# Will this change to a Trainium2 kernel pass its check?

The kernel runs 3 model parts in a row (gte, moonl, ernie) on the 8 cores of one Trainium2 chip. It is written with Tile and Bass and kept as a source tree under src/, which a build step joins into one file. The check builds it, runs it in the instruction-level simulator with the race detector on, and compares the outputs with a reference. The source before the change passes.

## The change

~~~diff
--- a/src/common/exchange.py
+++ b/src/common/exchange.py
@@ -1,12 +1,11 @@
 ALL = [list(range(8))]
-def send(tc, pieces, out):
-    with tc.collective(replica_groups=ALL, shared_outs=[out], sems=1) as cc:
-        total = 0
-        for dst, src, form, pattern in pieces:
-            total += cc.remote_dma_broadcast_einops(dst, src, remote_sem=cc.sems[0], **{form: pattern})
-        cc.wait_inc(cc.sems[0], total, acquire=[out])
-def gather(tc, out, mine):
-    send(tc, [(out, mine, "repeat", "R p f -> S p R f")], out)
-def scatter(tc, out, mine):
-    send(tc, [(out, mine, "rearrange", "R p S f -> S p R f")], out)
+def opened(tc, landing, sems):
+    return tc.collective(replica_groups=ALL, shared_outs=landing, sems=sems)
+def send(cc, sem, out, mine, form, pattern):
+    n = cc.remote_dma_broadcast_einops(out, mine, remote_sem=cc.sems[sem], **{form: pattern})
+    cc.wait_inc(cc.sems[sem], n, acquire=[out])
+def gather(cc, sem, out, mine):
+    send(cc, sem, out, mine, "repeat", "R p f -> S p R f")
+def scatter(cc, sem, out, mine):
+    send(cc, sem, out, mine, "rearrange", "R p S f -> S p R f")
 
--- a/src/moonl/plan.py
+++ b/src/moonl/plan.py
@@ -11,14 +11,14 @@
     p.up = a.at("w1", 22016, "moonl_up", [128, 8, 352])
     p.down = a.at("w1", 27648, "moonl_down", [128, 3, 1024])
     p.wo = a.at("w0", 0, "moonl_wo", [128, 8, 1024])
-    p.cs = a.at("act", 35840, "moonl_cs", [128, 2, 4, 16])
-    p.cs8 = a.at("act", 36096, "moonl_cs8", [128, 2, 4, 128])
-    p.cos = a.at("act", 38144, "moonl_cos", [128, 512])
-    p.sin = a.at("act", 39168, "moonl_sin", [128, 512])
-    p.own_cs = a.at("act", 40192, "moonl_own_cs", [64, 2, 16])
-    p.own_cs4 = a.at("act", 40256, "moonl_own_cs4", [64, 2, 64])
-    p.own_cos = a.at("act", 40512, "moonl_own_cos", [64, 64])
-    p.own_sin = a.at("act", 40640, "moonl_own_sin", [64, 64])
+    p.cs = a.at("act", 38400, "moonl_cs", [128, 2, 4, 16])
+    p.cs8 = a.at("act", 38656, "moonl_cs8", [128, 2, 4, 128])
+    p.cos = a.at("act", 40704, "moonl_cos", [128, 512])
+    p.sin = a.at("act", 41728, "moonl_sin", [128, 512])
+    p.own_cs = a.at("act", 42752, "moonl_own_cs", [64, 2, 16])
+    p.own_cs4 = a.at("act", 42816, "moonl_own_cs4", [64, 2, 64])
+    p.own_cos = a.at("act", 43072, "moonl_own_cos", [64, 64])
+    p.own_sin = a.at("act", 43200, "moonl_own_sin", [64, 64])
     p.sq = a.at("act", 22336, "moonl_sq", [128, 8, 64])
     p.r = a.at("act", 23360, "moonl_r", [128, 64], F32)
     p.h = a.at("act", 23616, "moonl_h", [128, 8, 64])
--- a/src/schedule.py
+++ b/src/schedule.py
@@ -25,8 +25,12 @@
 def run(tc, ins, outs):
     nc = tc.nc
     a, s = Arena(nc), sems.alloc(tc)
-    c, g = consts.place(a), gte_plan.place(a)
-    y0_dram = nc.dram_tensor("y0_gathered", [8, 80, 768], BF)
+    c, g, m, e = consts.place(a), gte_plan.place(a), moonl_plan.place(a), ernie_plan.place(a)
+    y0_dram, y1_dram = nc.dram_tensor("y0_gathered", [8, 80, 768], BF), nc.dram_tensor("y1_gathered", [8, 64, 1024], BF)
+    landing = [t[:] for t in (*g.mix, g.x1_all, g.y_all, y0_dram, m.h_all, m.lk_all, m.mix, m.h2_all, m.y_all, y1_dram, e.x_all, e.z_all, e.y_all)]
+    with tc.manual_schedule(), exchange.opened(tc, landing, 14) as cc:
+        program(tc, nc, ins, outs, cc, a, s, c, g, m, e, y0_dram, y1_dram)
+def program(tc, nc, ins, outs, cc, a, s, c, g, m, e, y0_dram, y1_dram):
     pid = nc.sync.partition_id()
     gte_rows.run(tc, nc, c, g, a, s, ins, nc.vector.partition_id())
     consts.build(nc, c)
@@ -34,59 +38,56 @@
     gte_mix.load_weights(nc, g, ins)
     gte_ffn.load_weights(nc, g, ins)
     gte_project.run(tc, nc, c, g, a, s)
+    moonl_load.load_weights(nc, m, ins)
+    moonl_load.load_ffn_weights(nc, m, ins)
+    ernie_load.load_angles(nc, e, ins)
     consts.vector_columns(nc, c, a.bank_bf(7))
     gte_attend.run(nc, c, g, a)
-    exchange.send(tc, [(g.mix[i][:], g.mix_send[i][:], "rearrange", "R p S i -> S p R i") for i in range(1)], g.mix[0][:])
-    exchange.send(tc, [(g.mix[1][:], g.mix_send[1][:], "rearrange", "R p S i -> S p R i")], g.mix[1][:])
+    for i in range(2):
+        exchange.scatter(cc, i, g.mix[i][:], g.mix_send[i][:])
     gte_mix.run(nc, c, g, a)
-    exchange.gather(tc, g.x1_all[:], g.x1[:].rearrange("p m r -> p (m r)"))
+    exchange.gather(cc, 2, g.x1_all[:], g.x1[:].rearrange("p m r -> p (m r)"))
+    moonl_load.load_mix_weights(nc, m, ins)
+    moonl_load.load_angles(nc, m, ins, pid)
     gte_ffn.run(nc, g, a)
-    exchange.scatter(tc, g.y_all[:], g.y_send[:])
-    gte_finish.run(nc, c, g, a)
-    gte_finish.rows(nc, c, g, a)
-    exchange.send(tc, [(y0_dram[:], g.y0_rows[:], "repeat", "R p f -> S R p f")], y0_dram[:])
-    gte_finish.store(nc, y0_dram, outs[0])
-    m = moonl_plan.place(a)
-    y1_dram = nc.dram_tensor("y1_gathered", [8, 64, 1024], BF)
-    moonl_load.load_angles(nc, m, ins, pid)
-    moonl_load.load_weights(nc, m, ins)
-    moonl_load.load_mix_weights(nc, m, ins)
-    moonl_load.load_ffn_weights(nc, m, ins)
+    exchange.scatter(cc, 3, g.y_all[:], g.y_send[:])
     moonl_load.pack(nc, m)
     moonl_load.spread_angles(nc, m)
     moonl_load.turn_angles(nc, c, m, a)
     nc.gpsimd.memset(m.lk[:], 0.0)
+    gte_finish.run(nc, c, g, a)
     moonl_enter.normed(nc, c, m, a, g.y0)
-    exchange.gather(tc, m.h_all[:], m.h[:].rearrange("p k i -> p (k i)"))
+    exchange.gather(cc, 4, m.h_all[:], m.h[:].rearrange("p k i -> p (k i)"))
     moonl_enter.latents(nc, c, m, a)
-    exchange.send(tc, [(m.lk_all[:].rearrange("p k (r i) -> p k r i", r=8), m.lk[:], "repeat", "R p k i -> S p k R i")], m.lk_all[:])
+    exchange.send(cc, 5, m.lk_all[:].rearrange("p k (r i) -> p k r i", r=8), m.lk[:], "repeat", "R p k i -> S p k R i")
+    gte_finish.rows(nc, c, g, a)
+    exchange.send(cc, 6, y0_dram[:], g.y0_rows[:], "repeat", "R p f -> S R p f")
+    ernie_load.load_weights(nc, e, ins)
+    ernie_load.load_ffn_weights(nc, e, ins)
     moonl_project.run(nc, m, a)
     moonl_attend.run(nc, c, m, a)
-    exchange.scatter(tc, m.mix[:], m.mix_send[:])
-    moonl_mix.run(nc, c, m, a, g.y0)
-    exchange.gather(tc, m.h2_all[:], m.h2[:].rearrange("p k i -> p (k i)"))
-    moonl_ffn.run(nc, m, a)
-    exchange.scatter(tc, m.y_all[:], m.y_send[:])
-    moonl_finish.run(nc, c, m, a)
-    moonl_finish.rows(nc, c, m, a)
-    exchange.send(tc, [(y1_dram[:], m.y1_rows[:], "repeat", "R p f -> S R p f")], y1_dram[:])
-    nc.sync.dma_start(out=outs[1][:].rearrange("(r p) f -> r p f", r=8), in_=y1_dram[:])
-    e = ernie_plan.place(a)
-    ernie_load.load_angles(nc, e, ins)
-    ernie_load.load_weights(nc, e, ins)
-    ernie_load.load_ffn_weights(nc, e, ins)
+    exchange.scatter(cc, 7, m.mix[:], m.mix_send[:])
+    gte_finish.store(nc, y0_dram, outs[0])
     ernie_load.load_values(nc, e, ins)
     ernie_load.build_turn(nc, c, e, a.bank_bf(7))
+    moonl_mix.run(nc, c, m, a, g.y0)
+    exchange.gather(cc, 8, m.h2_all[:], m.h2[:].rearrange("p k i -> p (k i)"))
+    moonl_ffn.run(nc, m, a)
+    exchange.scatter(cc, 9, m.y_all[:], m.y_send[:])
     ernie_load.turn_keys(nc, c, e, a, ins)
+    moonl_finish.run(nc, c, m, a)
     ernie_enter.slices(nc, e, m.y1)
-    exchange.scatter(tc, e.x_all[:], e.x_send[:])
+    exchange.scatter(cc, 10, e.x_all[:], e.x_send[:])
+    moonl_finish.rows(nc, c, m, a)
     ernie_enter.normed(nc, c, e, a)
     ernie_enter.project(nc, c, e, a)
+    exchange.send(cc, 11, y1_dram[:], m.y1_rows[:], "repeat", "R p f -> S R p f")
     ernie_attend.run(nc, c, e, a)
     ernie_mix.part(nc, c, e, a)
-    exchange.gather(tc, e.z_all[:], e.z_part[:])
+    exchange.gather(cc, 12, e.z_all[:], e.z_part[:])
+    nc.sync.dma_start(out=outs[1][:].rearrange("(r p) f -> r p f", r=8), in_=y1_dram[:])
     ernie_mix.normed(nc, c, e, a)
     ernie_ffn.run(nc, e, a)
-    exchange.gather(tc, e.y_all[:], e.y_part[:])
+    exchange.gather(cc, 13, e.y_all[:], e.y_part[:])
     ernie_finish.run(nc, c, e, a, outs[2])
 
~~~

## Review

The diff opens one collective with 14 semaphores around the whole program, enters tc.manual_schedule, moves moonl_cs and its neighbours up by 2560 in "act", and reorders loads. Where does each tile in the "act" region lie, according to every placement line in src/?

~~~text
$ grep -rnE 'a\.at\("act"' src
src/gte/plan.py:28:    p.pt = [a.at("act", 3200 * i, f"gte_pt{i}", [128, 5, 320]) for i in range(3)]
src/gte/plan.py:29:    p.diag = [a.at("act", 17792 + 640 * i, f"gte_diag{i}", [128, 320]) for i in range(3)]
src/gte/plan.py:30:    p.negm = a.at("act", 19712, "gte_negm", [128, 16], F32)
src/gte/plan.py:31:    p.rec = a.at("act", 19776, "gte_rec", [64, 320], F32)
src/gte/plan.py:32:    p.mix_send = [a.at("act", 21056, "gte_mix_send0", [128, 8, 40]), a.at("act", 21696, "gte_mix_send1", [64, 8, 40])]
src/gte/plan.py:34:    p.zb = a.at("act", 22336, "gte_zb", [128, 6, 80])
src/gte/plan.py:35:    p.c = a.at("act", 23296, "gte_c", [128, 6, 80], F32)
src/gte/plan.py:36:    p.sq = a.at("act", 25216, "gte_sq", [128, 6, 80])
src/gte/plan.py:37:    p.r = a.at("act", 26176, "gte_r", [128, 80], F32)
src/gte/plan.py:38:    p.n = a.at("act", 26496, "gte_n", [128, 6, 80], F32)
src/gte/plan.py:39:    p.x1 = a.at("act", 28416, "gte_x1", [128, 6, 80])
src/gte/plan.py:40:    p.y0 = a.at("act", 29376, "gte_y0", [128, 6, 80])
src/gte/plan.py:41:    p.y0_rows = a.at("act", 30336, "gte_y0_rows", [80, 768])
src/gte/plan.py:43:    p.act = [a.at("act", 31872 + 1280 * i, f"gte_act{i}", [128, 320], F32) for i in range(2)]
src/gte/plan.py:44:    p.hid = a.at("act", 34432, "gte_hid", [128, 3, 640])
src/gte/plan.py:45:    p.y_send = a.at("act", 0, "gte_y_send", [128, 8, 480])
src/ernie/plan.py:15:    p.x_send = a.at("act", 8192, "ernie_x_send", [128, 8, 48])
src/ernie/plan.py:17:    p.sq = a.at("act", 8960, "ernie_sq", [128, 8, 24])
src/ernie/plan.py:18:    p.r = a.at("act", 9344, "ernie_r", [128, 24], F32)
src/ernie/plan.py:19:    p.h = a.at("act", 9440, "ernie_h", [128, 8, 6])
src/ernie/plan.py:20:    p.qk = a.at("act", 9536, "ernie_qk", [128, 54])
src/ernie/plan.py:21:    p.qkr = a.at("act", 9664, "ernie_qkr", [128, 54])
src/ernie/plan.py:22:    p.vn = a.at("act", 9792, "ernie_vn", [128, 6], F32)
src/ernie/plan.py:23:    p.top = a.at("act", 9824, "ernie_top", [128, 48])
src/ernie/plan.py:24:    p.negm = a.at("act", 9920, "ernie_negm", [48, 1], F32)
src/ernie/plan.py:25:    p.diag = a.at("act", 9952, "ernie_diag", [48, 48])
src/ernie/plan.py:26:    p.pt = a.at("act", 10048, "ernie_pt", [128, 6, 11, 8])
src/ernie/plan.py:27:    p.pn = a.at("act", 11104, "ernie_pn", [128, 48], F32)
src/ernie/plan.py:28:    p.tot = a.at("act", 11296, "ernie_tot", [128, 48], F32)
src/ernie/plan.py:29:    p.o = a.at("act", 11488, "ernie_o", [128, 48], F32)
src/ernie/plan.py:30:    p.mix = a.at("act", 11680, "ernie_mix", [128, 48])
src/ernie/plan.py:31:    p.z_part = a.at("act", 11776, "ernie_z_part", [128, 48], F32)
src/ernie/plan.py:33:    p.z = a.at("act", 11968, "ernie_z", [128, 8, 24], F32)
src/ernie/plan.py:34:    p.h2 = a.at("act", 12736, "ernie_h2", [128, 8, 24])
src/ernie/plan.py:35:    p.act = a.at("act", 13120, "ernie_act", [128, 72], F32)
src/ernie/plan.py:36:    p.hid = a.at("act", 13408, "ernie_hid", [128, 3, 24])
src/ernie/plan.py:37:    p.y_part = a.at("act", 13568, "ernie_y_part", [128, 192], F32)
src/ernie/plan.py:39:    p.y = a.at("act", 14336, "ernie_y", [128, 192], F32)
src/ernie/plan.py:40:    p.y2 = a.at("act", 15104, "ernie_y2", [128, 8, 24])
src/ernie/plan.py:41:    p.y2_rows = a.at("act", 42816, "ernie_y2_rows", [24, 1024])
(69 lines in all)
~~~

The list gave gte and ernie "act" tiles but was cut before moonl's; gte_hid ends at 34432 + 3*640*2 = 38272 if two-byte, under the new moonl_cs at 38400. Open hazards: shared "act" bytes, gte_finish.rows after moonl_enter.normed, early weight loads, semaphore counts, queue order. From the moonl hunk: where do the moonl tiles lie, and in which regions do the weights lie?

~~~text
$ cat -n src/moonl/plan.py | sed -n '1,70p'
1	from types import SimpleNamespace
2	from src.common.arena import BF, F32
3	def place(a):
4	    p = SimpleNamespace()
5	    p.wq = a.at("w1", 0, "moonl_wq", [128, 8, 192])
6	    p.wq4 = a.at("w1", 3072, "moonl_wq4", [128, 8, 256])
7	    p.wkv = a.at("w1", 7168, "moonl_wkv", [128, 8, 320])
8	    p.lift = a.at("w1", 12288, "moonl_lift", [128, 2, 256])
9	    p.lift4 = a.at("w1", 13312, "moonl_lift4", [128, 2, 256])
10	    p.gate = a.at("w1", 16384, "moonl_gate", [128, 8, 352])
11	    p.up = a.at("w1", 22016, "moonl_up", [128, 8, 352])
12	    p.down = a.at("w1", 27648, "moonl_down", [128, 3, 1024])
13	    p.wo = a.at("w0", 0, "moonl_wo", [128, 8, 1024])
14	    p.cs = a.at("act", 35840, "moonl_cs", [128, 2, 4, 16])
15	    p.cs8 = a.at("act", 36096, "moonl_cs8", [128, 2, 4, 128])
16	    p.cos = a.at("act", 38144, "moonl_cos", [128, 512])
17	    p.sin = a.at("act", 39168, "moonl_sin", [128, 512])
18	    p.own_cs = a.at("act", 40192, "moonl_own_cs", [64, 2, 16])
19	    p.own_cs4 = a.at("act", 40256, "moonl_own_cs4", [64, 2, 64])
20	    p.own_cos = a.at("act", 40512, "moonl_own_cos", [64, 64])
21	    p.own_sin = a.at("act", 40640, "moonl_own_sin", [64, 64])
22	    p.sq = a.at("act", 22336, "moonl_sq", [128, 8, 64])
23	    p.r = a.at("act", 23360, "moonl_r", [128, 64], F32)
24	    p.h = a.at("act", 23616, "moonl_h", [128, 8, 64])
25	    p.lk = a.at("act", 24640, "moonl_lk", [128, 3, 64])
26	    p.kt_own = [a.at("act", 25024 + 256 * i, f"moonl_kt_own{i}", [32, 64], F32) for i in range(2)]
27	    p.h_all = a.at("rx", 16384, "moonl_h_all", [128, 8, 512])
28	    p.lk_all = a.at("rx", 24576, "moonl_lk_all", [128, 3, 512])
29	    p.qt = [a.at("act", 1024 * h, f"moonl_qt{h}", [96, 512]) for h in range(2)]
30	    p.kt = [a.at("act", 2048 + 1024 * h, f"moonl_kt{h}", [96, 512]) for h in range(2)]
31	    p.t = [a.at("act", 4096 + 2048 * i, f"moonl_t{i}", [64, 512], F32) for i in range(2)]
32	    p.va = a.at("act", 8192, "moonl_va", [128, 4, 2, 128])
33	    p.pt = [a.at("act", 10240 + 2560 * h, f"moonl_pt{h}", [128, 1280]) for h in range(2)]
34	    p.diag = [a.at("act", 15360 + 1024 * h, f"moonl_diag{h}", [128, 512]) for h in range(2)]
35	    p.negm = a.at("act", 17408, "moonl_negm", [128, 8], F32)
36	    p.rec = a.at("act", 17440, "moonl_rec", [64, 512], F32)
37	    p.mix_send = a.at("act", 19488, "moonl_mix_send", [128, 8, 64])
38	    p.mix = a.at("rx", 27648, "moonl_mix", [128, 8, 64])
39	    p.z = a.at("act", 25536, "moonl_z", [128, 8, 64], F32)
40	    p.h2 = a.at("act", 27584, "moonl_h2", [128, 8, 64])
41	    p.h2_all = a.at("rx", 0, "moonl_h2_all", [128, 8, 512])
42	    p.act = [a.at("act", 28608 + 2048 * i, f"moonl_act{i}", [128, 512], F32) for i in range(2)]
43	    p.hid = a.at("act", 32704, "moonl_hid", [128, 3, 512])
44	    p.y_send = a.at("act", 0, "moonl_y_send", [128, 8, 512])
45	    p.y_all = a.at("rx", 8192, "moonl_y_all", [128, 8, 512])
46	    p.y1 = a.at("act", 20512, "moonl_y1", [128, 8, 64])
47	    p.y1_rows = a.at("act", 40768, "moonl_y1_rows", [64, 1024])
48	    return p
~~~

The lines place moonl_lk at 24640 to 25024 (3 * 64 * 2 = 384), inside gte_c, 23296 to 25216 (6 * 80 * 4 = 1920). The diff now puts the memset of m.lk ahead of gte_finish.run. Which tiles do gte_finish.run and gte_finish.rows write and read?

~~~text
$ cat -n src/gte/finish.py | sed -n '1,50p'
1	from src.common import consts, norm
2	from src.gte.mix import scratch
3	def run(nc, c, p, a):
4	    flat = a.bank(0)[:, 0:480]
5	    for r in range(8):
6	        nc.tensor.matmul(flat, c.ident[:], p.y_all[:, r, :], start=r == 0, stop=False)
7	    nc.tensor.matmul(flat, c.ident[:], p.x1[:].rearrange("p m r -> p (m r)"), start=False, stop=True)
8	    z = flat.rearrange("p (m r) -> p m r", m=6)
9	    stat = [a.bank(1)[:, 0:80], a.bank(2)[:, 0:80]]
10	    norm.layer_norm(nc, c, z, scratch(p), consts.columns(c, "gte_g_m"), consts.columns(c, "gte_b_m"), c.eps_gte[:], stat, p.y0[:])
11	def rows(nc, c, p, a):
12	    bank = a.bank_bf(3)
13	    for m in range(6):
14	        nc.tensor.transpose(bank[0:80, 128 * m : 128 * m + 128], p.y0[:, m, :], c.ident[:])
15	    nc.vector.tensor_copy(p.y0_rows[:], bank[0:80, 0:768])
16	def store(nc, gathered, out):
17	    nc.sync.dma_start(out=out[128:640, :].rearrange("(s i) d -> s i d", s=8), in_=gathered[:, 0:64, :])
18	    nc.sync.dma_start(out=out[0:128, :].rearrange("(s i) d -> s i d", s=8), in_=gathered[:, 64:80, :])
~~~

The moonl plan also puts moonl_sq, moonl_r and moonl_h at 22336 to 24640, over gte_zb and gte_c, and the diff sends m.lk after moonl_enter.latents. Which parts of m.lk do normed and latents write, and what is left to the memset?

~~~text
$ cat -n src/moonl/enter.py | sed -n '1,50p'
1	from concourse import mybir
2	from src.common import consts, norm
3	from src.moonl.config import FOLD
4	OP, ACT = mybir.AluOpType, mybir.ActivationFunctionType
5	def rows_of(y0):
6	    return y0[:, :, 0:64]
7	def normed(nc, c, p, a, y0):
8	    x = rows_of(y0)
9	    nc.scalar.activation(p.sq[:, 0:6, :], x, ACT.Square)
10	    norm.rms_scale(nc, c, p.sq, FOLD, c.eps_wide[:], a.bank(4)[:, 0:64], p.r[:])
11	    gain = consts.columns(c, "moonl_g_a")
12	    norm.rms_apply(nc, x, gain, p.r[:], p.h, FOLD)
13	def latents(nc, c, p, a):
14	    down = a.bank(5)[:, 0:192].rearrange("p (m r) -> p m r", m=3)
15	    for m, (lo, hi) in enumerate(((0, 128), (128, 256), (256, 320))):
16	        for k in range(8):
17	            nc.tensor.matmul(down[0 : hi - lo, m, :], p.wkv[:, k, lo:hi], p.h[:, k, :], start=k == 0, stop=k == 7)
18	    nc.scalar.activation(p.sq[:, 0:2, :], down[:, 0:2, :], ACT.Square)
19	    norm.rms_scale(nc, c, p.sq, (0, 1), c.eps_latent[:], a.bank(4)[:, 0:64], p.r[:])
20	    norm.rms_apply(nc, down, consts.columns(c, "moonl_g_c"), p.r[:], p.lk, (0, 1))
21	    nc.vector.tensor_tensor(p.kt_own[0][:], down[0:32, 2, :], p.own_cos[0:32, :], OP.mult)
22	    nc.vector.tensor_tensor(p.kt_own[1][:], down[32:64, 2, :], p.own_sin[32:64, :], OP.mult)
23	    nc.vector.tensor_tensor(p.lk[0:32, 2, :], p.kt_own[0][:], p.kt_own[1][:], OP.add)
~~~

finish.py line 10 passes scratch(p) to norm.layer_norm, which has yet to be seen writing gte_c; enter.py line 23 writes rows 0 to 32 of the third block of m.lk, and line 20 applies blocks (0, 1), so rows 32 to 128 at 24896 to 25024 likely rest on the memset. From finish.py line 2: which tiles does scratch in src/gte/mix.py hand over?

~~~text
$ cat -n src/gte/mix.py | sed -n '1,40p'
1	from types import SimpleNamespace
2	from src.common import consts, norm
3	def load_weights(nc, p, ins):
4	    by_group = ins["gte_w_o"][:].rearrange("(g f) n -> f g n", g=4)
5	    nc.sync.dma_start(out=p.wo_a[:], in_=by_group[0:128])
6	    nc.sync.dma_start(out=p.wo_b[:], in_=by_group[128:192])
7	def scratch(p):
8	    return SimpleNamespace(zb=p.zb[:], c=p.c[:], sq=p.sq[:], r=p.r[:], n=p.n[:])
9	def run(nc, c, p, a):
10	    z = a.bank(2)[:, 0:480].rearrange("p (m r) -> p m r", m=6)
11	    nc.tensor.matmul(a.bank(2)[:, 0:480], c.ident[:], p.xown[:].rearrange("p k i -> p (k i)"), start=True, stop=False, skip_group_check=True)
12	    for m in range(6):
13	        cols = slice(128 * m, 128 * m + 128)
14	        for g in range(4):
15	            nc.tensor.matmul(z[:, m, :], p.wo_a[:, g, cols], p.mix[0][:, 2 * g : 2 * g + 2, :], start=False, stop=False, skip_group_check=True)
16	            nc.tensor.matmul(z[:, m, :], p.wo_b[:, g, cols], p.mix[1][:, 2 * g : 2 * g + 2, :], start=False, stop=g == 3, skip_group_check=True)
17	    stat = [a.bank(3)[:, 0:80], a.bank(4)[:, 0:80]]
18	    norm.layer_norm(nc, c, z, scratch(p), consts.columns(c, "gte_g_a"), consts.columns(c, "gte_b_a"), c.eps_gte[:], stat, p.x1[:])
~~~

scratch in gte/mix.py line 8 hands over zb, c, sq, r and n, and line 18 uses them as line 10 of gte/finish.py does. From those lines: which of these does layer_norm in src/common/norm.py write and on which engine, and which blocks does rms_apply write?

~~~text
$ cat -n src/common/norm.py | sed -n '1,60p'
1	from concourse import mybir
2	OP, ACT = mybir.AluOpType, mybir.ActivationFunctionType
3	def sum_features(nc, c, out, squares, order):
4	    for i, chunk in enumerate(order):
5	        nc.tensor.matmul(out, c.ones[:], squares[:, chunk, :], start=i == 0, stop=i == len(order) - 1)
6	def over_chunks(ap, chunks):
7	    return ap.unsqueeze(1).broadcast_to([ap.shape[0], chunks, ap.shape[1]])
8	def layer_norm(nc, c, z, t, gain, bias, eps, stat, out):
9	    n, rows = z.shape[1], z.shape[2]
10	    width = 128 * n
11	    nc.scalar.copy(t.zb, z)
12	    nc.vector.tensor_copy(t.n, z)
13	    sum_features(nc, c, stat[0], t.zb, range(n))
14	    nc.vector.scalar_tensor_tensor(t.c, over_chunks(stat[0], n), -1.0 / width, t.n, OP.mult, OP.add)
15	    nc.scalar.activation(t.sq, t.c, ACT.Square)
16	    sum_features(nc, c, stat[1], t.sq, range(n))
17	    rsqrt(nc, t.r, stat[1], eps)
18	    nc.vector.tensor_tensor(t.n, t.c, over_chunks(t.r, n), OP.mult)
19	    for i in range(n):
20	        nc.vector.tensor_scalar(out[:, i, :], t.n[:, i, :], gain[:, i : i + 1], bias[:, i : i + 1], OP.mult, OP.add)
21	def rsqrt(nc, out, total, eps):
22	    nc.scalar.activation(out, total, ACT.Ln, bias=eps)
23	    nc.scalar.activation(out, out, ACT.Exp, scale=-0.5)
24	def rms_scale(nc, c, squares, order, eps, stat, r):
25	    sum_features(nc, c, stat, squares, order)
26	    rsqrt(nc, r, stat, eps)
27	def rms_apply(nc, z, gain, r, out, order):
28	    for i, chunk in enumerate(order):
29	        nc.vector.scalar_tensor_tensor(out[:, i, :], z[:, chunk, :], gain[:, i : i + 1], r, OP.mult, OP.mult)
~~~

layer_norm writes all six blocks of t.c on the vector engine at norm.py line 14, and rms_apply with two blocks writes only blocks 0 and 1 of m.lk, so the memset's zeros at 24896 to 25024 stand open to gte_c. From the import in moonl/plan.py: does src/common/arena.py make each tile its own tensor, and what orders two tiles on shared bytes?

~~~text
$ cat -n src/common/arena.py | sed -n '1,60p'
1	from concourse import mybir
2	BF, F32 = mybir.dt.bfloat16, mybir.dt.float32
3	REGIONS = {
4	    "const": (0, 4096),
5	    "w0": (4096, 38912),
6	    "w1": (43008, 33792),
7	    "w2": (76800, 18432),
8	    "kv": (95232, 42240),
9	    "rx": (137472, 28928),
10	    "act": (166400, 45312),
11	}
12	SIZE = 211712
13	class Arena:
14	    def __init__(self, nc):
15	        slab = nc.alloc_sbuf_tensor("arena", [128, SIZE], mybir.dt.uint8)
16	        self.nc, self.base = nc, nc.lookup_mloc(slab).addr
17	        self.pair = [nc.alloc_psum_tensor(f"pair{i}", [128, 1024], F32) for i in range(4)]
18	    def at(self, region, offset, name, shape, dtype=BF):
19	        start, size = REGIONS[region]
20	        bytes_ = mybir.dt.size(dtype)
21	        for n in shape[1:]:
22	            bytes_ *= n
23	        assert offset % 32 == 0 and offset + bytes_ <= size, (region, name, offset, bytes_)
24	        return self.nc.alloc_sbuf_tensor_at(name, shape, dtype, offset=self.base + start + offset)
25	    def bank(self, i):
26	        return self.pair[i // 2][:, 512 * (i % 2) : 512 * (i % 2) + 512]
27	    def bank_bf(self, i):
28	        return self.bank(i).bitcast(BF)
~~~

arena.py line 24 makes each tile its own tensor at a fixed address in one slab; the lines assert alignment and fit, and show no ordering of overlaps. From alloc_sbuf_tensor_at on that line: where do the docs treat overlapping tensors and stale or foreign bytes?

~~~text
$ grep -rnE 'alloc_sbuf_tensor_at|another tensor|other tensor|stale|[Uu]ninitiali[sz]ed|overlapping (tensor|byte|address)|owner' docs
(library or docs, not printed)
~~~

The grep pointed, among others, to programming-models/02-tile.md line 154, where placements by alloc_sbuf_tensor_at that share bytes and have different names count as aliases; outside the body of a critical section, and at its edges, Tile orders their accesses as if they overlapped in a single tensor. That line does not settle the simulator's reading check. Around line 154: does aliasing make an old tensor's bytes unreadable, and what does item 5 ask?

~~~text
$ cat -n docs/trainium-docs/programming-models/02-tile.md | sed -n '140,175p'
(library or docs, not printed)
~~~

02-tile.md line 154 has Tile order accesses to such differently named aliases outside the body of a critical section and at its edges, so gte_c's write likely follows the memset; the lines name no rule for reading foreign bytes. Item 5 concerns memory reused outside that alias rule. From enter.py line 23 and the diff's landing list: who reads or writes lk and lk_all, and which "rx" bytes do remote writes share?

~~~text
$ grep -rnE '"rx"|lk_all|\.lk\b' src
src/gte/plan.py:33:    p.mix = [a.at("rx", 27648, "gte_mix0", [128, 8, 40]), a.at("rx", 28288, "gte_mix1", [64, 8, 40])]
src/gte/plan.py:42:    p.x1_all = a.at("rx", 0, "gte_x1_all", [128, 8, 480])
src/gte/plan.py:46:    p.y_all = a.at("rx", 8192, "gte_y_all", [128, 8, 480])
src/ernie/plan.py:16:    p.x_all = a.at("rx", 16384, "ernie_x_all", [128, 8, 48])
src/ernie/plan.py:32:    p.z_all = a.at("rx", 17408, "ernie_z_all", [128, 8, 48], F32)
src/ernie/plan.py:38:    p.y_all = a.at("rx", 19456, "ernie_y_all", [128, 8, 192], F32)
src/moonl/project.py:17:    lat = p.lk_all
src/moonl/project.py:28:            nc.tensor.matmul(bank[:, j, :], p.lk_all[:, k, 128 * j : 128 * j + 128], p.lift4[:, k, 128:256], start=k == 0, stop=k == 1)
src/moonl/plan.py:25:    p.lk = a.at("act", 24640, "moonl_lk", [128, 3, 64])
src/moonl/plan.py:27:    p.h_all = a.at("rx", 16384, "moonl_h_all", [128, 8, 512])
src/moonl/plan.py:28:    p.lk_all = a.at("rx", 24576, "moonl_lk_all", [128, 3, 512])
src/moonl/plan.py:38:    p.mix = a.at("rx", 27648, "moonl_mix", [128, 8, 64])
src/moonl/plan.py:41:    p.h2_all = a.at("rx", 0, "moonl_h2_all", [128, 8, 512])
src/moonl/plan.py:45:    p.y_all = a.at("rx", 8192, "moonl_y_all", [128, 8, 512])
src/moonl/enter.py:20:    norm.rms_apply(nc, down, consts.columns(c, "moonl_g_c"), p.r[:], p.lk, (0, 1))
src/moonl/enter.py:23:    nc.vector.tensor_tensor(p.lk[0:32, 2, :], p.kt_own[0][:], p.kt_own[1][:], OP.add)
src/schedule.py:58:    nc.gpsimd.memset(m.lk[:], 0.0)
src/schedule.py:62:    exchange.send(tc, [(m.lk_all[:].rearrange("p k (r i) -> p k r i", r=8), m.lk[:], "repeat", "R p k i -> S p k R i")], m.lk_all[:])
src/common/arena.py:9:    "rx": (137472, 28928),
~~~

The lk lines show no rewrite of rows 32 to 128 of block 2 after the memset, and project.py line 17 aliases lk_all. The "rx" shares are h2_all over gte_x1_all, moonl y_all over gte y_all, moonl mix over gte_mix, and ernie tiles over h_all, of which ernie_y_all (19456 to 25600) also lies over lk_all. From the alias placements in arena.py: which rule in the library reports a read of bytes another tensor wrote?

~~~text
$ grep -rnE '(read|reads|reading).{0,80}(another tensor|other tensor|different tensor|unwritten|uninitiali|overwritten|last written|never written|clobber)|(overwritten|clobbered|written) by (another|a different|other)' lib/concourse
(library or docs, not printed)
~~~

The grep pointed to bass_interp_rust.pyi lines 461 to 462: by default the check raises when a tensor is read on bytes that were never written or that a different tensor wrote last. The hazard is rows 32 to 128 of moonl_lk at 24896 to 25024, over gte_c. From those lines: is there an exception that lets a remote DMA source read such bytes?

~~~text
$ cat -n lib/concourse/bass_interp_rust.pyi | sed -n '435,490p'
(library or docs, not printed)
~~~

Lines 443 and 461 to 463 of bass_interp_rust.pyi show a per-byte tracker of last writers whose check, on by default, raises on bytes that were never written or that a different tensor wrote last; they name no exception for remote DMA sources, though that reader's code was not read. The moonl_lk hazard weighs most. Does the check on the changed kernel stop at a read of moonl_lk after gte_c was written?

## Verdict

1. The change moves the memset of m.lk ahead of gte_finish.run; before, it stood after gte_finish.run and gte_finish.rows. It moves moonl_cs and its neighbours, but not moonl_lk.
2. moonl_lk lies at "act" 24640 to 25024 (3 * 64 * 2 = 384). gte_c lies at 23296 to 25216 (6 * 80 * 4 = 1920), so it covers moonl_lk.
3. gte/finish.py line 10 passes scratch(p), whose c is p.c (gte/mix.py line 8). norm.py line 14 writes all of t.c on the vector engine, after the memset in program order. 02-tile.md line 154 has Tile order accesses to such differently named placements on shared bytes outside the body of a critical section and at its edges, so this is likely not a race.
4. enter.py line 20 rewrites blocks 0 and 1 of lk, and line 23 rewrites rows 0 to 32 of block 2. Rows 32 to 128 of block 2, at 24896 to 25024, keep gte_c's bytes.
5. The send into m.lk_all reads m.lk[:] whole. The shadow memory by default raises on bytes that another tensor wrote last (bass_interp_rust.pyi lines 461 to 463). That is a bad read.
6. The new moonl_cs at 38400 starts above gte_hid's end, 34432 + 3840 = 38272, which closes that overlap.
7. Still open: cross-core order of the "rx" landings without a collective per send, the early weight loads, y1_rows at 40768 over the moved moonl_cos and moonl_sin, semaphore reuse and queue order. They weigh less than step 5.

Forecast: bad read.

## The check

~~~text
tile_stack_gte_moonl_ernie.py: 34 modules, 1034 lines
E   concourse.bass_interp.WorkerFailure: Worker process crashed during simulation: 1 (exit code 1), 2 (exit code 1), 3 (exit code 1), 4 (exit code 1), 5 (exit code 1), 6 (exit code 1), 7 (exit code 1), 8 (exit code 1)
E   Worker 1 raised RuntimeError: Attempt to read data for sbuf tensor timed_kernel/moonl_lk_179 (id: 92) accessed memory that's potentially conflicting with
E     - timed_kernel/gte_c_146 (debug: Some(OpDebugInfo(OpDebugInfoData { op_name: None, tensorizer_id: None, filename: Some("tile_stack_gte_moonl_ernie.py"), lineno: Some(27), bass_funcname: Some("common_arena__Arena.at"), kernel_name: Some("test_tile_stack_gte_moonl_ernie:timed_kernel"), 
E    [len(self.mem_ids) = 164]
E   caused by RuntimeError: in instruction I-1052: OpDebugInfo(OpDebugInfoData { op_name: None, tensorizer_id: None, filename: Some("tile_stack_gte_moonl_ernie.py"), lineno: Some(93), bass_funcname: Some("common_exchange__send"), kernel_name: Some("test_tile_stack_gte_moonl_ernie:timed_kernel"), 
E   (The other workers' errors are in this exception's `raised`, and on stderr.)
1 failed
~~~

## Finding the cause

The output answers yes: worker 1 stops at instruction I-1052, in common_exchange__send, reading moonl_lk where gte_c conflicts. The cause is the order of memset and gte_finish.run, so the patch swaps these two lines of src/schedule.py. Does the kernel pass with the zeros written after layer_norm has written gte_c, and before latents?

The message names a read of moonl_lk on bytes held by gte_c, in instruction I-1052 from common_exchange__send. src/moonl/plan.py line 25 puts moonl_lk at 24640 to 25024, inside gte_c at 23296 to 25216 (src/gte/plan.py line 35). The change put the memset of m.lk ahead of gte_finish.run. That call reaches src/common/norm.py line 14, which writes all six blocks of gte_c over the zeros. Afterwards src/moonl/enter.py lines 20 and 23 rewrite blocks 0 and 1 and rows 0 to 32 of block 2, but not rows 32 to 128 of block 2. The send of m.lk[:] into m.lk_all then reads those rows as well, where gte_c wrote last. The memset stood after gte_finish.run before the change.

~~~diff
--- a/src/schedule.py
+++ b/src/schedule.py
@@ -54,8 +54,8 @@
     moonl_load.pack(nc, m)
     moonl_load.spread_angles(nc, m)
     moonl_load.turn_angles(nc, c, m, a)
+    gte_finish.run(nc, c, g, a)
     nc.gpsimd.memset(m.lk[:], 0.0)
-    gte_finish.run(nc, c, g, a)
     moonl_enter.normed(nc, c, m, a, g.y0)
     exchange.gather(cc, 4, m.h_all[:], m.h[:].rearrange("p k i -> p (k i)"))
     moonl_enter.latents(nc, c, m, a)
~~~

The read of moonl_lk likely finds its own bytes, since the memset now follows the last write of gte_c and precedes latents. The kernel likely passes; the cross-core order of the "rx" landings and the early weight loads remain unproven by lines read.

~~~text
tile_stack_gte_moonl_ernie.py: 34 modules, 1034 lines
E   concourse.bass_interp.WorkerFailure: Worker process crashed during simulation: 2 (exit code 1), 4 (exit code 1), 5 (exit code 1), 6 (exit code 1), 7 (exit code 1), 8 (exit code 1)
E   Worker 2 raised RuntimeError: Attempt to read data for sbuf tensor timed_kernel/moonl_wq4_160 (id: 73) accessed memory that's potentially conflicting with
E     - timed_kernel/ernie_wo_212 (debug: Some(OpDebugInfo(OpDebugInfoData { op_name: None, tensorizer_id: None, filename: Some("tile_stack_gte_moonl_ernie.py"), lineno: Some(27), bass_funcname: Some("common_arena__Arena.at"), kernel_name: Some("test_tile_stack_gte_moonl_ernie:timed_kernel"), 
E    [len(self.mem_ids) = 164]
E   caused by RuntimeError: in instruction I-2307: OpDebugInfo(OpDebugInfoData { op_name: None, tensorizer_id: None, filename: Some("tile_stack_gte_moonl_ernie.py"), lineno: Some(906), bass_funcname: Some("moonl_project__queries"), kernel_name: Some("test_tile_stack_gte_moonl_ernie:timed_kernel"), 
E   (The other workers' errors are in this exception's `raised`, and on stderr.)
1 failed
~~~

No, the kernel does not pass: the moonl_lk read is gone, but worker 2 now reads moonl_wq4 where ernie_wo was written, in moonl_project__queries. The changed schedule puts ernie_load.load_weights before moonl_project.run. From the name ernie_wo: where does src/ernie/plan.py place the ernie weights?

~~~text
$ cat -n src/ernie/plan.py | sed -n '1,45p'
1	from types import SimpleNamespace
2	from src.common.arena import BF, F32
3	def place(a):
4	    p = SimpleNamespace()
5	    p.wq = a.at("w0", 16384, "ernie_wq", [128, 8, 1024])
6	    p.wk = a.at("w0", 32768, "ernie_wk", [128, 8, 128])
7	    p.wv = a.at("w0", 34816, "ernie_wv", [128, 8, 128])
8	    p.wo = a.at("w1", 0, "ernie_wo", [128, 8, 1024])
9	    p.gate = a.at("w2", 0, "ernie_gate", [128, 8, 384])
10	    p.up = a.at("w2", 6144, "ernie_up", [128, 8, 384])
11	    p.down = a.at("w2", 12288, "ernie_down", [128, 3, 1024])
12	    p.v = a.at("kv", 0, "ernie_v", [128, 6, 11, 128])
13	    p.kt = a.at("kv", 16896, "ernie_kt", [128, 6, 1408])
14	    p.k = [a.at("kv", 33792 + 2816 * i, f"ernie_k{i}", [128, 11, 128]) for i in range(3)]
15	    p.x_send = a.at("act", 8192, "ernie_x_send", [128, 8, 48])
16	    p.x_all = a.at("rx", 16384, "ernie_x_all", [128, 8, 48])
17	    p.sq = a.at("act", 8960, "ernie_sq", [128, 8, 24])
18	    p.r = a.at("act", 9344, "ernie_r", [128, 24], F32)
19	    p.h = a.at("act", 9440, "ernie_h", [128, 8, 6])
20	    p.qk = a.at("act", 9536, "ernie_qk", [128, 54])
21	    p.qkr = a.at("act", 9664, "ernie_qkr", [128, 54])
22	    p.vn = a.at("act", 9792, "ernie_vn", [128, 6], F32)
23	    p.top = a.at("act", 9824, "ernie_top", [128, 48])
24	    p.negm = a.at("act", 9920, "ernie_negm", [48, 1], F32)
25	    p.diag = a.at("act", 9952, "ernie_diag", [48, 48])
26	    p.pt = a.at("act", 10048, "ernie_pt", [128, 6, 11, 8])
27	    p.pn = a.at("act", 11104, "ernie_pn", [128, 48], F32)
28	    p.tot = a.at("act", 11296, "ernie_tot", [128, 48], F32)
29	    p.o = a.at("act", 11488, "ernie_o", [128, 48], F32)
30	    p.mix = a.at("act", 11680, "ernie_mix", [128, 48])
31	    p.z_part = a.at("act", 11776, "ernie_z_part", [128, 48], F32)
32	    p.z_all = a.at("rx", 17408, "ernie_z_all", [128, 8, 48], F32)
33	    p.z = a.at("act", 11968, "ernie_z", [128, 8, 24], F32)
34	    p.h2 = a.at("act", 12736, "ernie_h2", [128, 8, 24])
35	    p.act = a.at("act", 13120, "ernie_act", [128, 72], F32)
36	    p.hid = a.at("act", 13408, "ernie_hid", [128, 3, 24])
37	    p.y_part = a.at("act", 13568, "ernie_y_part", [128, 192], F32)
38	    p.y_all = a.at("rx", 19456, "ernie_y_all", [128, 8, 192], F32)
39	    p.y = a.at("act", 14336, "ernie_y", [128, 192], F32)
40	    p.y2 = a.at("act", 15104, "ernie_y2", [128, 8, 24])
41	    p.y2_rows = a.at("act", 42816, "ernie_y2_rows", [24, 1024])
42	    p.cs = a.at("const", 2720, "ernie_cs", [2, 64])
43	    p.cs2 = a.at("const", 2848, "ernie_cs2", [2, 128])
44	    p.cols = a.at("const", 3104, "ernie_cols", [128, 2], F32)
45	    p.turn_a = a.at("const", 3136, "ernie_turn_a", [128, 128])
~~~

ernie_wo takes "w1" 0 to 16384 (8 * 1024 * 2), over moonl_wq, moonl_wq4, moonl_wkv, moonl_lift and moonl_lift4; ernie_wq starts at "w0" 16384, where moonl_wo ends (8 * 1024 * 2). From the moved calls: on which queues do load_weights, load_ffn_weights and load_values of ernie load?

~~~text
$ grep -rnE '^def |dma_start' src/ernie/load.py
3:def load_angles(nc, p, ins):
4:    nc.sync.dma_start(out=p.cs[0:1, :], in_=ins["ernie_cos"][:])
5:    nc.sync.dma_start(out=p.cs[1:2, :], in_=ins["ernie_sin"][:])
6:def build_turn(nc, c, p, bank_bf):
15:def load_weights(nc, p, ins):
17:        nc.sync.dma_start(out=w[:], in_=ins["ernie_w_" + name][:].rearrange("(c p) n -> p c n", p=128))
18:def load_ffn_weights(nc, p, ins):
20:        nc.sync.dma_start(out=w[:], in_=ins["ernie_w_" + name][:].rearrange("(c p) n -> p c n", p=128))
21:def load_values(nc, p, ins):
23:        nc.sync.dma_start(out=p.v[:, u], in_=ins["ernie_v_past"][u, 0].rearrange("(p j) e -> p j e", p=128))
24:def turn_keys(nc, c, p, a, ins):
27:        nc.sync.dma_start(out=k[:], in_=ins["ernie_k_past"][u, 0].rearrange("(p j) e -> p j e", p=128))
~~~

The reads and writes of moonl's attention weights decide when ernie_wo may land in "w1". From the moonl plan's names: which lines of src/moonl read or fill wq, wq4, wkv, lift and lift4?

~~~text
$ grep -rnE 'p\.(wq|wq4|wkv|lift|lift4)\b' src/moonl
src/moonl/project.py:8:            nc.tensor.matmul(out, p.wq4[:, k, 128 * m : 128 * m + 128], h[:, :, k, :], start=k == 0, stop=k == 7)
src/moonl/project.py:20:        nc.tensor.matmul(out, p.lift4[:, k, 0:128], lat[:, k, :], start=k == 0, stop=k == 1)
src/moonl/project.py:28:            nc.tensor.matmul(bank[:, j, :], p.lk_all[:, k, 128 * j : 128 * j + 128], p.lift4[:, k, 128:256], start=k == 0, stop=k == 1)
src/moonl/plan.py:5:    p.wq = a.at("w1", 0, "moonl_wq", [128, 8, 192])
src/moonl/plan.py:6:    p.wq4 = a.at("w1", 3072, "moonl_wq4", [128, 8, 256])
src/moonl/plan.py:7:    p.wkv = a.at("w1", 7168, "moonl_wkv", [128, 8, 320])
src/moonl/plan.py:8:    p.lift = a.at("w1", 12288, "moonl_lift", [128, 2, 256])
src/moonl/plan.py:9:    p.lift4 = a.at("w1", 13312, "moonl_lift4", [128, 2, 256])
src/moonl/enter.py:17:            nc.tensor.matmul(down[0 : hi - lo, m, :], p.wkv[:, k, lo:hi], p.h[:, k, :], start=k == 0, stop=k == 7)
src/moonl/load.py:9:    nc.sync.dma_start(out=p.wkv[:, :, 0:288], in_=by_rows("moonl_w_kv"))
src/moonl/load.py:10:    nc.sync.dma_start(out=p.wq[:], in_=by_rows("moonl_w_q"))
src/moonl/load.py:11:    nc.sync.dma_start(out=p.lift[:], in_=by_rows("moonl_w_lift"))
src/moonl/load.py:21:    q = p.wq[:].rearrange("p c (h e) -> p c h e", h=2)
src/moonl/load.py:22:    nc.gpsimd.tensor_copy(p.wq4[:, :, 0:128].rearrange("p c (h e) -> p c h e", h=2), q[:, :, :, 0:64])
src/moonl/load.py:23:    nc.gpsimd.tensor_copy(p.wq4[:, :, 128:192].rearrange("p c (h e) -> p c h e", h=2), q[:, :, :, 64:96])
src/moonl/load.py:25:        out = p.wq4[:, :, 192:256].rearrange("p c (h s e) -> p c h s e", h=2, s=2)[:, :, :, side, :]
src/moonl/load.py:27:        nc.gpsimd.tensor_copy(p.wkv[:, :, 288 + 16 * side : 304 + 16 * side], p.wkv[:, :, 272 - 16 * side : 288 - 16 * side])
src/moonl/load.py:28:    lift = p.lift[:].rearrange("p c (h s e) -> p c h s e", h=2, s=2)
src/moonl/load.py:30:        nc.gpsimd.tensor_copy(p.lift4[:, :, 128 * s : 128 * s + 128].rearrange("p c (h e) -> p c h e", h=2), lift[:, :, :, s, :])
~~~

The moonl plan places its weights in "w0" and "w1", and the ernie plan places its weights in "w0", "w1" and "w2" and its tiles v, kt and k in "kv". From the ernie plan's regions: which gte tiles lie in "w0", "w1", "w2" and "kv"?

~~~text
$ grep -rnE 'a\.at\("(w0|w1|w2|kv)"' src/gte/plan.py
5:    p.wq = a.at("w0", 0, "gte_wq", [128, 6, 384])
6:    p.wk = a.at("w0", 4608, "gte_wk", [128, 6, 384])
7:    p.wv = a.at("w0", 9216, "gte_wv", [128, 6, 192])
8:    p.wo_a = a.at("w0", 11520, "gte_wo_a", [128, 4, 768])
9:    p.wo_b = a.at("w0", 17664, "gte_wo_b", [64, 4, 768])
10:    p.gate = a.at("w0", 23808, "gte_gate", [128, 6, 384])
11:    p.up = a.at("w0", 28416, "gte_up", [128, 6, 384])
12:    p.down = a.at("w0", 33024, "gte_down", [128, 3, 768])
13:    p.rows = a.at("kv", 0, "gte_rows", [128, 5, 768])
14:    p.cs = a.at("kv", 7680, "gte_cs", [128, 2, 5, 32])
15:    p.cs4 = a.at("kv", 8320, "gte_cs4", [128, 2, 5, 128])
16:    p.xt = a.at("kv", 10880, "gte_xt", [128, 6, 640])
17:    p.xq = a.at("kv", 18560, "gte_xq", [128, 6, 320])
18:    p.cst = a.at("kv", 22400, "gte_cst", [128, 2, 640])
19:    p.csq = a.at("kv", 24960, "gte_csq", [128, 2, 320])
20:    p.qt = a.at("kv", 26240, "gte_qt", [128, 2, 320])
21:    p.kt = a.at("kv", 27520, "gte_kt", [128, 2, 640])
22:    p.va = a.at("kv", 30080, "gte_va", [128, 5, 3, 128])
23:    p.t = [a.at("kv", 33920 + 1280 * i, f"gte_t{i}", [128, 320], F32) for i in range(4)]
24:    p.brow = a.at("kv", 39040, "gte_brow", [1, 2, 384])
25:    p.bv = a.at("kv", 40576, "gte_bv", [1, 192])
26:    p.bcol = a.at("kv", 40960, "gte_bcol", [128, 6], F32)
27:    p.xown = a.at("kv", 40992, "gte_xown", [128, 6, 80])
~~~

The patched src/schedule.py decides the order of the loads against moonl_project.run. From the failing queries call: what does the file now hold from the collective down to the last exchange?

~~~text
$ cat -n src/schedule.py | sed -n '25,95p'
25	def run(tc, ins, outs):
26	    nc = tc.nc
27	    a, s = Arena(nc), sems.alloc(tc)
28	    c, g, m, e = consts.place(a), gte_plan.place(a), moonl_plan.place(a), ernie_plan.place(a)
29	    y0_dram, y1_dram = nc.dram_tensor("y0_gathered", [8, 80, 768], BF), nc.dram_tensor("y1_gathered", [8, 64, 1024], BF)
30	    landing = [t[:] for t in (*g.mix, g.x1_all, g.y_all, y0_dram, m.h_all, m.lk_all, m.mix, m.h2_all, m.y_all, y1_dram, e.x_all, e.z_all, e.y_all)]
31	    with tc.manual_schedule(), exchange.opened(tc, landing, 14) as cc:
32	        program(tc, nc, ins, outs, cc, a, s, c, g, m, e, y0_dram, y1_dram)
33	def program(tc, nc, ins, outs, cc, a, s, c, g, m, e, y0_dram, y1_dram):
34	    pid = nc.sync.partition_id()
35	    gte_rows.run(tc, nc, c, g, a, s, ins, nc.vector.partition_id())
36	    consts.build(nc, c)
37	    consts.load_vectors(nc, c, ins)
38	    gte_mix.load_weights(nc, g, ins)
39	    gte_ffn.load_weights(nc, g, ins)
40	    gte_project.run(tc, nc, c, g, a, s)
41	    moonl_load.load_weights(nc, m, ins)
42	    moonl_load.load_ffn_weights(nc, m, ins)
43	    ernie_load.load_angles(nc, e, ins)
44	    consts.vector_columns(nc, c, a.bank_bf(7))
45	    gte_attend.run(nc, c, g, a)
46	    for i in range(2):
47	        exchange.scatter(cc, i, g.mix[i][:], g.mix_send[i][:])
48	    gte_mix.run(nc, c, g, a)
49	    exchange.gather(cc, 2, g.x1_all[:], g.x1[:].rearrange("p m r -> p (m r)"))
50	    moonl_load.load_mix_weights(nc, m, ins)
51	    moonl_load.load_angles(nc, m, ins, pid)
52	    gte_ffn.run(nc, g, a)
53	    exchange.scatter(cc, 3, g.y_all[:], g.y_send[:])
54	    moonl_load.pack(nc, m)
55	    moonl_load.spread_angles(nc, m)
56	    moonl_load.turn_angles(nc, c, m, a)
57	    gte_finish.run(nc, c, g, a)
58	    nc.gpsimd.memset(m.lk[:], 0.0)
59	    moonl_enter.normed(nc, c, m, a, g.y0)
60	    exchange.gather(cc, 4, m.h_all[:], m.h[:].rearrange("p k i -> p (k i)"))
61	    moonl_enter.latents(nc, c, m, a)
62	    exchange.send(cc, 5, m.lk_all[:].rearrange("p k (r i) -> p k r i", r=8), m.lk[:], "repeat", "R p k i -> S p k R i")
63	    gte_finish.rows(nc, c, g, a)
64	    exchange.send(cc, 6, y0_dram[:], g.y0_rows[:], "repeat", "R p f -> S R p f")
65	    ernie_load.load_weights(nc, e, ins)
66	    ernie_load.load_ffn_weights(nc, e, ins)
67	    moonl_project.run(nc, m, a)
68	    moonl_attend.run(nc, c, m, a)
69	    exchange.scatter(cc, 7, m.mix[:], m.mix_send[:])
70	    gte_finish.store(nc, y0_dram, outs[0])
71	    ernie_load.load_values(nc, e, ins)
72	    ernie_load.build_turn(nc, c, e, a.bank_bf(7))
73	    moonl_mix.run(nc, c, m, a, g.y0)
74	    exchange.gather(cc, 8, m.h2_all[:], m.h2[:].rearrange("p k i -> p (k i)"))
75	    moonl_ffn.run(nc, m, a)
76	    exchange.scatter(cc, 9, m.y_all[:], m.y_send[:])
77	    ernie_load.turn_keys(nc, c, e, a, ins)
78	    moonl_finish.run(nc, c, m, a)
79	    ernie_enter.slices(nc, e, m.y1)
80	    exchange.scatter(cc, 10, e.x_all[:], e.x_send[:])
81	    moonl_finish.rows(nc, c, m, a)
82	    ernie_enter.normed(nc, c, e, a)
83	    ernie_enter.project(nc, c, e, a)
84	    exchange.send(cc, 11, y1_dram[:], m.y1_rows[:], "repeat", "R p f -> S R p f")
85	    ernie_attend.run(nc, c, e, a)
86	    ernie_mix.part(nc, c, e, a)
87	    exchange.gather(cc, 12, e.z_all[:], e.z_part[:])
88	    nc.sync.dma_start(out=outs[1][:].rearrange("(r p) f -> r p f", r=8), in_=y1_dram[:])
89	    ernie_mix.normed(nc, c, e, a)
90	    ernie_ffn.run(nc, e, a)
91	    exchange.gather(cc, 13, e.y_all[:], e.y_part[:])
92	    ernie_finish.run(nc, c, e, a, outs[2])
~~~

load_weights sits at schedule.py line 65, two lines before moonl_project.run, and src/moonl reads wq4 and lift4 in project.py lines 8, 20 and 28; wkv is read at enter.py line 17 and wq and lift in load.py. Changed line 43 also loads ernie_cs early into "const". Do other tiles share its bytes, 2720 to 2848?

~~~text
$ grep -rnE 'at\("const"' src
src/ernie/plan.py:42:    p.cs = a.at("const", 2720, "ernie_cs", [2, 64])
src/ernie/plan.py:43:    p.cs2 = a.at("const", 2848, "ernie_cs2", [2, 128])
src/ernie/plan.py:44:    p.cols = a.at("const", 3104, "ernie_cols", [128, 2], F32)
src/ernie/plan.py:45:    p.turn_a = a.at("const", 3136, "ernie_turn_a", [128, 128])
src/common/consts.py:13:        ident=a.at("const", 0, "ident", [128, 128]),
src/common/consts.py:14:        ones=a.at("const", 256, "ones", [128, 128]),
src/common/consts.py:15:        mask=a.at("const", 512, "mask", [128, 128]),
src/common/consts.py:16:        mask_t=a.at("const", 768, "mask_t", [128, 128]),
src/common/consts.py:17:        half=a.at("const", 1024, "half", [128, 128]),
src/common/consts.py:18:        swap_signed=a.at("const", 1280, "swap_signed", [128, 128]),
src/common/consts.py:19:        turn=a.at("const", 1536, "turn", [128, 128]),
src/common/consts.py:20:        rows=a.at("const", 1792, "vec_rows", [ROWS, 128]),
src/common/consts.py:21:        cols=a.at("const", 2048, "vec_cols", [128, ROWS], F32),
src/common/consts.py:22:        zeros=a.at("const", 2304, "zeros", [128, 128]),
src/common/consts.py:23:        eps_gte=a.at("const", 2624, "eps_gte", [128, 1], F32),
src/common/consts.py:24:        eps_wide=a.at("const", 2656, "eps_wide", [128, 1], F32),
src/common/consts.py:25:        eps_latent=a.at("const", 2688, "eps_latent", [128, 1], F32),
~~~

The load lines of src/ernie/load.py at 15 to 20 were printed without their loop heads. From ernie_wo in the message: in which order does load_weights take its matrices, and is "wo" among them?

~~~text
$ cat -n src/ernie/load.py | sed -n '1,40p'
1	from concourse import mybir
2	OP = mybir.AluOpType
3	def load_angles(nc, p, ins):
4	    nc.sync.dma_start(out=p.cs[0:1, :], in_=ins["ernie_cos"][:])
5	    nc.sync.dma_start(out=p.cs[1:2, :], in_=ins["ernie_sin"][:])
6	def build_turn(nc, c, p, bank_bf):
7	    pairs = p.cs2[:].rearrange("p (i two) -> p i two", two=2)
8	    for side in range(2):
9	        nc.gpsimd.tensor_copy(pairs[:, :, side], p.cs[:])
10	    nc.tensor.transpose(bank_bf[:, 0:2], p.cs2[:], c.ident[0:2, 0:2])
11	    nc.vector.tensor_copy(p.cols[:], bank_bf[:, 0:2])
12	    nc.gpsimd.tensor_scalar(p.turn_a[:], c.swap_signed[:], p.cols[:, 1:2], None, OP.mult)
13	    nc.gpsimd.tensor_scalar(c.turn[:], c.ident[:], p.cols[:, 0:1], None, OP.mult)
14	    nc.gpsimd.tensor_tensor(c.turn[:], c.turn[:], p.turn_a[:], OP.add)
15	def load_weights(nc, p, ins):
16	    for w, name in ((p.wq, "q"), (p.wk, "k"), (p.wv, "v"), (p.wo, "o")):
17	        nc.sync.dma_start(out=w[:], in_=ins["ernie_w_" + name][:].rearrange("(c p) n -> p c n", p=128))
18	def load_ffn_weights(nc, p, ins):
19	    for w, name in ((p.gate, "gate"), (p.up, "up"), (p.down, "down")):
20	        nc.sync.dma_start(out=w[:], in_=ins["ernie_w_" + name][:].rearrange("(c p) n -> p c n", p=128))
21	def load_values(nc, p, ins):
22	    for u in range(6):
23	        nc.sync.dma_start(out=p.v[:, u], in_=ins["ernie_v_past"][u, 0].rearrange("(p j) e -> p j e", p=128))
24	def turn_keys(nc, c, p, a, ins):
25	    for u in range(6):
26	        k = p.k[u % 3]
27	        nc.sync.dma_start(out=k[:], in_=ins["ernie_k_past"][u, 0].rearrange("(p j) e -> p j e", p=128))
28	        both = a.pair[u % 2][:].bitcast(p.k[0].dtype)
29	        for j in range(11):
30	            nc.tensor.transpose(both[:, 128 * j : 128 * j + 128], k[:, j, :], c.ident[:])
31	        if u % 2:
32	            nc.scalar.copy(p.kt[:, u, :], both[:, 0:1408])
33	        else:
34	            nc.vector.tensor_copy(p.kt[:, u, :], both[:, 0:1408])
~~~

The "const" list shows no tile over ernie_cs: eps_latent ends at 2688 + 4 and ernie_cs2 starts at 2848. load_weights takes q, k, v, then o, so wo is among them, on the sync queue. The patch moves that call behind moonl_project.run. Does the kernel pass once ernie_wo lands after the last read of wq4 and lift4?

The message names a read of moonl_wq4 on bytes that ernie_wo wrote, in moonl_project__queries. src/ernie/plan.py line 8 puts ernie_wo at "w1" 0 to 16384 (8 * 1024 * 2). src/moonl/plan.py lines 6 and 9 put moonl_wq4 at 3072 and moonl_lift4 at 13312, inside it. The change put ernie_load.load_weights (src/schedule.py line 65), whose last DMA loads wo (src/ernie/load.py line 16), ahead of moonl_project.run (line 67). Program order thus makes the load an earlier access, and project.py lines 8, 20 and 28 then read the replaced bytes. Before the change, the load stood behind moonl_finish.rows, after these reads.

~~~diff
--- a/src/schedule.py
+++ b/src/schedule.py
@@ -62,9 +62,9 @@
     exchange.send(cc, 5, m.lk_all[:].rearrange("p k (r i) -> p k r i", r=8), m.lk[:], "repeat", "R p k i -> S p k R i")
     gte_finish.rows(nc, c, g, a)
     exchange.send(cc, 6, y0_dram[:], g.y0_rows[:], "repeat", "R p f -> S R p f")
-    ernie_load.load_weights(nc, e, ins)
     ernie_load.load_ffn_weights(nc, e, ins)
     moonl_project.run(nc, m, a)
+    ernie_load.load_weights(nc, e, ins)
     moonl_attend.run(nc, c, m, a)
     exchange.scatter(cc, 7, m.mix[:], m.mix_send[:])
     gte_finish.store(nc, y0_dram, outs[0])
~~~

The load of ernie_wo now follows the reads of moonl_wq4 and moonl_lift4 and still precedes moonl_attend, so both reads likely find their own bytes. The kernel likely passes; the cross-core order of the "rx" landings is still not proven by lines read.

~~~text
tile_stack_gte_moonl_ernie.py: 34 modules, 1034 lines
Relative error of output 0 in the simulator: 3.593e-03
Relative error of output 1 in the simulator: 6.305e-03
Relative error of output 2 in the simulator: 8.138e-03
1 passed
~~~

The fix was run again with one part left out at a time (lines of the changed kernel):
- src/schedule.py:57: needed; without it: E   concourse.bass_interp.WorkerFailure: Worker process crashed during simulation: 1 (exit code 1), 2 (exit code 1), 3 (exit code 1), 4 (exit code 1), 5 (exit code 1), 6 (exit code 1), 7 (exit code 1)
- src/schedule.py:58: needed; without it: E   concourse.bass_interp.WorkerFailure: Worker process crashed during simulation: 1 (exit code 1), 2 (exit code 1), 3 (exit code 1), 4 (exit code 1), 5 (exit code 1), 6 (exit code 1), 7 (exit code 1)
- src/schedule.py:65: needed; without it: E   concourse.bass_interp.WorkerFailure: Worker process crashed during simulation: 1 (exit code 1), 2 (exit code 1), 3 (exit code 1), 4 (exit code 1), 6 (exit code 1), 8 (exit code 1)
- src/schedule.py:68: needed; without it: E   concourse.bass_interp.WorkerFailure: Worker process crashed during simulation: 1 (exit code 1), 3 (exit code 1), 4 (exit code 1), 5 (exit code 1), 6 (exit code 1), 7 (exit code 1), 8 (exit code 1)

## Why

The change fails at two places in src/schedule.py. It put the memset of moonl_lk ahead of gte_finish.run, whose layer_norm writes gte_c over the same "act" bytes; latents leaves rows 32 to 128 of block 2 alone, and the first run stopped at the send's read of moonl_lk. It also put ernie_load.load_weights ahead of moonl_project.run, so ernie_wo overwrote moonl_wq4 in "w1"; the run after the first patch stopped there. With both orders restored the check passed. The first try slipped in leaving that load early: ernie_wo, at 0 to 16384, covers moonl_wq4 at 3072. In these runs, moonl_lk and moonl_wq4 failed where another tile's write to their bytes stood between their own write and the read in program order, and held where that write stood before or after both.

Read before the verdict: src/moonl/plan.py:1-70, src/gte/finish.py:1-50, src/moonl/enter.py:1-50, src/gte/mix.py:1-40, src/common/norm.py:1-60, src/common/arena.py:1-60, docs/trainium-docs/programming-models/02-tile.md:140-175, lib/concourse/bass_interp_rust.pyi:435-490.
